# Will this change to a Trainium2 kernel pass its check?

The kernel runs 3 model parts in a row (dinov, qwen, clip) on the 8 cores of one Trainium2 chip. It is written with Tile and Bass and kept as a source tree under src/, which a build step joins into one file. The check builds it, runs it in the instruction-level simulator with the race detector on, and compares the outputs with a reference. The source before the change passes.

## The change

~~~diff
--- a/src/clip/output.py
+++ b/src/clip/output.py
@@ -6,7 +6,7 @@
     nc, tc = k.nc, k.tc
     banks = [k.bank("t", [ch.own, 5 * P], BF16) for _ in range(2)]
     turned, copied = tc.alloc_semaphore(f"turned_{ch.name}"), tc.alloc_semaphore(f"copied_{ch.name}")
-    done = {(turned, 2): [], (copied, 2): [y[:], xb[:], *(ps[:] for ps in banks)]}
+    done = {(turned, 2): [k.t["ident"][:]], (copied, 2): [y[:], xb[:], *(ps[:] for ps in banks)]}
     with tc.tile_critical(name=f"turn_{ch.name}", done=done):
         for half, ps in enumerate(banks):
             for i in range(5):
--- a/src/common/exchange.py
+++ b/src/common/exchange.py
@@ -3,8 +3,8 @@
 from src.common.cores import ALL_ENGINES, ARMS, CROSS_DIE, die_of, engine_count, EVERYONE, Here, SAME_DIE
 from src.common.names import ENG, N_CORES
 class _Read:
-    def __init__(self, kind, sem, count, sources):
-        self.kind, self.sem, self.count, self.sources = kind, sem, count, sources
+    def __init__(self, kind, sem, counts, sources):
+        self.kind, self.sem, self.counts, self.sources = kind, sem, counts, sources
 def arrivals(transfers):
     counts = [0] * N_CORES
     for core in range(N_CORES):
@@ -43,19 +43,28 @@
         ]
         if not tiles and kind is None:
             chosen = self._reading[: len(self._reading) - left]
+        wait = lambda read, core: self.cc.wait_inc(
+            read.sem, read.counts[core], acquire_for_writing=read.sources, block_collective=True
+        )
+        uneven = [r for r in chosen if len(set(r.counts)) > 1]
         for read in chosen:
-            self.cc.wait_inc(read.sem, read.count, acquire_for_writing=read.sources, block_collective=True)
-            self._settled.append(read.sem)
+            if read not in uneven:
+                wait(read, 0)
+        for arm in self.tc.SwitchCoreId([ENG.Pool], n=ARMS) if uneven else ():
+            for read in uneven:
+                if read.counts[Here(arm).core]:
+                    wait(read, Here(arm).core)
+        self._settled += [r.sem for r in chosen]
         self._reading = [r for r in self._reading if r not in chosen]
-    def _local(self, kind, count, sources):
+    def _local(self, kind, counts, sources):
         if self._limit is not None:
             self.settle(left=self._limit - 1)
-        read = _Read(kind, self._settled.pop(0) if self._settled else self._free.pop(0), count, sources)
+        read = _Read(kind, self._settled.pop(0) if self._settled else self._free.pop(0), counts, sources)
         self._reading.append(read)
         return read.sem
     def _broadcast(self, kind, dst, src, **pattern):
         sem = self._arrival(kind)
-        local = self._local(kind, self.nc.gpsimd.remote_dma_broadcast_local_sem_inc, [src])
+        local = self._local(kind, [self.nc.gpsimd.remote_dma_broadcast_local_sem_inc] * N_CORES, [src])
         inc = self.cc.remote_dma_broadcast_einops(dst, src, remote_sem=sem, local_sem=local, **pattern)
         self.cc.wait_inc(sem, inc, acquire=[dst])
     def gather(self, kind, dst, src):
@@ -70,8 +79,8 @@
             self.cc.wait_entry_barrier(synchronizes=[])
     def send(self, kind, transfers, landing, sources, wait=True):
         sem, counts = self._arrival(kind), arrivals(transfers)
-        reads = {sum(engine_count(mask) for mask, _ in transfers(core)) for core in range(N_CORES)}
-        local = self._local(kind, *reads, sources) if len(reads) == 1 else None
+        reads = [sum(engine_count(mask) for mask, _ in transfers(core)) for core in range(N_CORES)]
+        local = self._local(kind, reads, sources)
         own_wait = wait and len(set(counts)) > 1
         for arm in self.tc.SwitchCoreId([ENG.Pool], n=ARMS):
             here = Here(arm)
@@ -100,19 +109,20 @@
         self.send(kind, transfers, [buf[:, 1:4, :]], [buf[:, 0, :]])
     def to_rank0(self, *parts, engines=(ENG.SP,)):
         sems = [self._arrival(part.kind) for part in parts]
+        masks = [0] + [ALL_ENGINES if die_of(core) == 0 else CROSS_DIE for core in range(1, N_CORES)]
+        counts = [engine_count(mask) for mask in masks]
+        reads = [self._local(part.kind, counts, [part.src]) for part in parts]
         for arm in self.tc.SwitchCoreId([ENG.Pool, *engines], n=ARMS):
             here = Here(arm)
             if here.core == 0:
                 self.cc.wait_entry_barrier(synchronizes=[])
                 for part in parts:
                     part.own()
-            for sem, part in zip(sems, parts):
+            for sem, read, part in zip(sems, reads, parts):
                 if here.core:
-                    mask = ALL_ENGINES if die_of(here.core) == 0 else CROSS_DIE
-                    self._issue(here, [(mask, [(part.place(here.core), part.src, [0])])], sem)
+                    self._issue(here, [(masks[here.core], [(part.place(here.core), part.src, [0])])], sem, read)
                 else:
-                    count = 3 * engine_count(ALL_ENGINES) + 4 * engine_count(CROSS_DIE)
-                    self.cc.wait_inc(sem, count, acquire=[part.landing])
+                    self.cc.wait_inc(sem, sum(counts), acquire=[part.landing])
                     part.store()
 class RowsPart:
     def __init__(self, kind, landing, place, src, store, own=lambda: None):
--- a/src/dinov/kernel.py
+++ b/src/dinov/kernel.py
@@ -55,7 +55,8 @@
     k.rows = [pool.tile([TG, G, n * P], BF16, name=f"rows{c}") for c, (_, n, _) in enumerate(OUT_CHUNKS)]
     k.next_input = next_input
     shared = [k.h2all, k.hid_got, k.x2h, *(t[:, :] for t in k.landing), *k.next_input.tiles]
-    k.exchange.open(shared, G + NFC + 2 + len(OUT_CHUNKS) + READS, READS, alternate=True)
+    pairs = G + NFC + 1
+    k.exchange.open(shared, 2 * pairs + 1 + 3 * len(OUT_CHUNKS), alternate=True)
 def mlp_stages(k, got_all, next_input):
     tc = k.tc
     k.stream.next(BEHIND_ATTENTION, after=got_all)
--- a/src/qwen/plans.py
+++ b/src/qwen/plans.py
@@ -1,4 +1,4 @@
-FIRST_LOADS = 8
+FIRST_LOADS = 3 + 8
 FIRST = """
 O W9 W1 A.xt A.gb A.sq W1 CA A.ga W1 A.dg W1 A.sp V0 A.kp A.vp A.tb A.kb A.kB A.rm
 A.kc A.kr B.xt W1 A.vm W1 A.vb B.sq A.kk A.qb1 A.rs A.q00 B.gb A.qB1 W2 B.ga B.dg
--- a/src/qwen/schedule.py
+++ b/src/qwen/schedule.py
@@ -152,7 +152,7 @@
     k.orow = k.scratch.at(k.scratch.PT, [OWN, D], BF16, "orow")
     a, b = (Finish(k, x) for x in range(2))
     k.next_input = next_input
-    k.ex.open([k.hall[0], *k.obuf, *k.next_input.tiles], 24)
+    k.ex.open([k.hall[0], *k.obuf, *k.next_input.tiles], 28)
     groups = ((0, 4), (4, 7), (7, 10), (10, 12))
     received = k.recv
     def reduce_last_of_a():
--- a/src/schedule.py
+++ b/src/schedule.py
@@ -7,7 +7,7 @@
 from src.qwen.schedule import last_mlp, run_layers
 def ahead_of_qwen(dinov, qwen):
     load = lambda count=1: dinov.stream.next(count, after=dinov.last_matmul, under_way=2)
-    return {5: lambda: prepare(qwen)} | {i: load for i in range(6, 17)}
+    return {3: lambda: prepare(qwen)} | {i: load for i in range(4, 12)}
 def run_program(program, ins, outs):
     dinov, qwen, clip = Dinov(program, ins["dinov"], outs[0]), Qwen(program, ins["qwen"], outs[1]), Clip(program, ins["clip"], outs[2])
     for loads in (dinov_loads(dinov), qwen_loads(qwen), clip_loads(clip)):
~~~

## Review

The change alters src/common/exchange.py most: local semaphores now cover uneven sends and to_rank0. This opens the file in its old state to see how semaphores are taken, settled and reused. Which lines set _free, _settled and _limit?

~~~text
$ cat -n src/common/exchange.py | sed -n '1,80p'
1	import contextlib
2	from concourse import bass
3	from src.common.cores import ALL_ENGINES, ARMS, CROSS_DIE, die_of, engine_count, EVERYONE, Here, SAME_DIE
4	from src.common.names import ENG, N_CORES
5	class _Read:
6	    def __init__(self, kind, sem, count, sources):
7	        self.kind, self.sem, self.count, self.sources = kind, sem, count, sources
8	def arrivals(transfers):
9	    counts = [0] * N_CORES
10	    for core in range(N_CORES):
11	        for mask, pieces in transfers(core):
12	            for to in {t for _, _, targets in pieces for t in targets}:
13	                counts[to] += engine_count(mask)
14	    return counts
15	class Exchange:
16	    def __init__(self, tc):
17	        self.tc, self.nc = tc, tc.nc
18	        self._block = contextlib.ExitStack()
19	        self.cc = None
20	    def open(self, landing, sems, reads=None, alternate=False):
21	        self.close()
22	        landing = [t if isinstance(t, bass.AP) else t[:] for t in landing]
23	        block = self.tc.collective(
24	            replica_groups=EVERYONE, shared_outs=landing, sems=sems, alternate_barrier_sems=alternate
25	        )
26	        self.cc = self._block.enter_context(block)
27	        self._free, self._kinds, self._reading, self._limit = list(self.cc.sems), {}, [], reads
28	        self._due, self._settled = {}, []
29	    def close(self):
30	        if self.cc is not None:
31	            self.settle()
32	            self._block.close()
33	            self.cc = None
34	    def _arrival(self, kind):
35	        if kind not in self._kinds:
36	            self._kinds[kind] = self._free.pop(0)
37	        return self._kinds[kind]
38	    def settle(self, *tiles, kind=None, left=0):
39	        names = {t[:].tensor.name for t in tiles}
40	        chosen = [
41	            r for r in self._reading
42	            if (names and any(s.tensor.name in names for s in r.sources)) or (kind is not None and r.kind == kind)
43	        ]
44	        if not tiles and kind is None:
45	            chosen = self._reading[: len(self._reading) - left]
46	        for read in chosen:
47	            self.cc.wait_inc(read.sem, read.count, acquire_for_writing=read.sources, block_collective=True)
48	            self._settled.append(read.sem)
49	        self._reading = [r for r in self._reading if r not in chosen]
50	    def _local(self, kind, count, sources):
51	        if self._limit is not None:
52	            self.settle(left=self._limit - 1)
53	        read = _Read(kind, self._settled.pop(0) if self._settled else self._free.pop(0), count, sources)
54	        self._reading.append(read)
55	        return read.sem
56	    def _broadcast(self, kind, dst, src, **pattern):
57	        sem = self._arrival(kind)
58	        local = self._local(kind, self.nc.gpsimd.remote_dma_broadcast_local_sem_inc, [src])
59	        inc = self.cc.remote_dma_broadcast_einops(dst, src, remote_sem=sem, local_sem=local, **pattern)
60	        self.cc.wait_inc(sem, inc, acquire=[dst])
61	    def gather(self, kind, dst, src):
62	        self._broadcast(kind, dst, src, repeat="R p f -> S p R f")
63	    def scatter(self, kind, dst, src):
64	        self._broadcast(kind, dst, src, rearrange="R p S f -> S p R f")
65	    def _issue(self, core_here, transfers, sem, local=None):
66	        transfers = [core_here.transfer(mask, pieces, sem) for mask, pieces in transfers]
67	        if transfers:
68	            self.cc.remote_dma_fused(transfers, local_sem=local)
69	        else:
70	            self.cc.wait_entry_barrier(synchronizes=[])
71	    def send(self, kind, transfers, landing, sources, wait=True):
72	        sem, counts = self._arrival(kind), arrivals(transfers)
73	        reads = {sum(engine_count(mask) for mask, _ in transfers(core)) for core in range(N_CORES)}
74	        local = self._local(kind, *reads, sources) if len(reads) == 1 else None
75	        own_wait = wait and len(set(counts)) > 1
76	        for arm in self.tc.SwitchCoreId([ENG.Pool], n=ARMS):
77	            here = Here(arm)
78	            self._issue(here, transfers(here.core), sem, local)
79	            if own_wait and counts[here.core]:
80	                self.cc.wait_inc(sem, counts[here.core], acquire=landing)
~~~

The answer: open sets _free from cc.sems, _limit from reads, and _settled to an empty list; _local reuses settled semaphores before free ones. Hazards to follow: too few semaphores in _free, unsettled sources at close. The class Exchange in exchange.py has open, settle, gather, scatter and send among its methods. This looks for the users over the whole of src/. Which lines call open, send, settle, to_rank0, gather, scatter and close, and with which kinds?

~~~text
$ grep -rnE '(ex|exchange)\.(open|close|send|settle|to_rank0|gather|scatter|[a-z_0-9]+)\(' src
src/qwen/first.py:122:        self.k.ex.spread(f"kv{self.x}", self.kv.rearrange("p d c t -> p d (c t)"))
src/qwen/schedule.py:155:    k.ex.open([k.hall[0], *k.obuf, *k.next_input.tiles], 24)
src/qwen/finish.py:20:            k.ex.settle(k.orow)
src/qwen/finish.py:43:        k.ex.to_rank0(RowsPart(kind, buf, lambda core: buf[:, core - 1, :], src, store, own))
src/qwen/attention.py:48:        k.ex.settle(k.hs)
src/qwen/attention.py:66:        k.ex.gather("late", k.late_all[:], k.late[:])
src/qwen/attention.py:81:        self.k.ex.swap("h", (self.h_peer, self.h_own))
src/qwen/attention.py:95:        self.k.ex.settle(self.k.kv)
src/qwen/attention.py:120:        self.k.ex.spread(f"kv{self.x}", self.kv.rearrange("p d c t -> p d (c t)"))
src/qwen/attention.py:237:            k.ex.settle(k.ysend)
src/qwen/attention.py:241:        k.ex.swap(f"y{x}{h}", (k.yrecv[x][:, cols], k.ysend[:, cols]))
src/qwen/ffn.py:7:    k.ex.gather(kind, k.hall[x][:, :, cols], flat[:, cols])
src/qwen/ffn.py:137:            k.ex.settle(k.send)
src/qwen/ffn.py:169:    k.ex.scatter(kind, k.recv[:, :, c0:c1], k.send[:, :, c0:c1])
src/qwen/entry.py:55:    k.ex.open([k.kv, k.hp, *k.yrecv, *k.hall, k.late_all, k.recv], 30)
src/common/handover.py:13:        self.exchange.send(name, transfers, [], sources, wait=False)
src/common/handover.py:15:        self.exchange.arrived(name, [t[:] for t in tiles or self.tiles])
src/clip/main.py:111:    k.exchange.close()
src/clip/norm.py:59:    k.exchange.settle(kind=("h", ch.name))
src/clip/attention.py:60:        k.exchange.settle(kind=("k", l - 1, ch.name))
src/clip/attention.py:80:        k.exchange.settle(kind=("v", l - 1, ch.name))
src/clip/attention.py:234:    k.exchange.settle(kind=("part", ch.name))
src/clip/comms.py:15:    k.exchange.send(("h", ch.name), lambda core: [(ALL_ENGINES, [(own(core), own(core), mates(core))])], [h[:]], [h[:]])
src/clip/comms.py:21:    k.exchange.send(("part", ch.name), transfers, [dst[:]], [src[:]])
src/clip/comms.py:31:    k.exchange.swap(("kv"[which], l, ch.name), *moves, flip=GROUP, landing=landing)
src/clip/comms.py:41:    k.exchange.send(("out", ch.name), transfers, landing, [src[:]])
src/clip/comms.py:48:    k.exchange.open(landing, 21 + READS, READS, alternate=True)
src/dinov/mlp.py:47:    k.exchange.swap(f"hid{f0}", *parts)
src/dinov/mlp.py:50:    k.exchange.swap("x2", (k.x2h[:, 1], lambda core: halves[:, 1 - core % 2, :, :]))
src/dinov/mlp.py:128:    k.exchange.to_rank0(RowsPart(f"rows{c}", whole, at, mine[:], store))
src/dinov/qkv.py:68:        self.k.exchange.swap(f"h{self.c}", (self.k.h_peer[self.c][:], self.k.h_own[self.c][:]))
src/dinov/oproj.py:100:    k.exchange.swap(f"h2{g}", (k.h2[G + g][:], k.h2[g][:]))
src/dinov/kernel.py:15:    k.exchange.open([k.h, k.gotA, k.gotB], NC + 2 + READS, READS, alternate=True)
src/dinov/kernel.py:44:    k.exchange.scatter("gotA", k.gotA[:], by_owner(k.mixA))
src/dinov/kernel.py:45:    k.exchange.scatter("gotB", k.gotB[0:E], by_owner(k.mixB))
src/dinov/kernel.py:58:    k.exchange.open(shared, G + NFC + 2 + len(OUT_CHUNKS) + READS, READS, alternate=True)
~~~

The change also moves FIRST_LOADS from 8 to 3 + 8 and the keys of ahead_of_qwen. Which lines of src/ use FIRST_LOADS, ahead_of_qwen, under_way and the stream's next, so that the order of the loads can be followed?

~~~text
$ grep -rnE 'FIRST_LOADS|ahead_of_qwen|under_way|stream\.next|prepare\(' src
src/qwen/prologue.py:116:def prepare(k):
src/qwen/schedule.py:10:from src.qwen.plans import BESIDE, FIRST, FIRST_B, FIRST_LOADS, LAST_COLUMNS, LOADS, REDUCES
src/qwen/schedule.py:110:    load = {"L": lambda: k.stream.next(after=k.last_matmul)}
src/qwen/schedule.py:120:        "O": lambda: k.stream.next(FIRST_LOADS), "CA": lambda: make_rope_tables(k, 0),
src/qwen/schedule.py:166:    steps["L"] = lambda: k.stream.next(after=k.last_matmul, under_way=2)
src/qwen/plans.py:1:FIRST_LOADS = 8
src/qwen/ffn.py:114:                    k.stream.next(loads, after=k.last_matmul)
src/schedule.py:8:def ahead_of_qwen(dinov, qwen):
src/schedule.py:9:    load = lambda count=1: dinov.stream.next(count, after=dinov.last_matmul, under_way=2)
src/schedule.py:10:    return {5: lambda: prepare(qwen)} | {i: load for i in range(6, 17)}
src/schedule.py:18:    down_stages(dinov, ahead_of_qwen(dinov, qwen))
src/common/stream.py:3:    def __init__(self, name, make, parts, under_way=None):
src/common/stream.py:4:        self.name, self.make, self.parts, self.under_way = name, make, parts, under_way
src/common/stream.py:13:    def next(self, count=1, after=None, under_way=None):
src/common/stream.py:19:            limit = under_way or load.under_way
src/common/weights.py:11:    def load(self, block, name, i, under_way=None):
src/common/weights.py:18:        return Load(f"{name} {block} {i}", make, lambda tile: self.parts(block, name, piece, tile), under_way)
src/common/weights.py:19:    def loads(self, block, *names, columns=None, under_way=None):
src/common/weights.py:21:            self.load(block, name, i, under_way)
src/clip/weights.py:36:        out += k.w.loads(l, "w_k", "w_v", "w_q", under_way=DEPTH["qkv"][l])
src/clip/weights.py:39:            out += k.w.loads(l, f"w_{name}", under_way=DEPTH[name][l])
src/clip/weights.py:43:    k.stream.next(count, after=max(due, key=lambda m: m[0])[1] if due else None)
src/dinov/loads.py:49:    block = lambda c, way: k.w.loads(0, "w_gate", "w_up", columns=(c * FC, FC), under_way=way)
src/dinov/loads.py:60:            for load in k.w.loads(0, name, columns=(c * FC, FC), under_way=late[i])
src/dinov/qkv.py:101:        k.stream.next(FIRST)
src/dinov/qkv.py:118:        k.stream.next(SECOND, after=scaled)
src/dinov/qkv.py:168:        k.stream.next(after=k.chunk_stored)
src/dinov/qkv.py:247:    k.stream.next(BESIDE_ATTENTION, after=k.chunk_stored)
src/dinov/kernel.py:61:    k.stream.next(BEHIND_ATTENTION, after=got_all)
src/dinov/kernel.py:63:    start_loads = lambda after: k.stream.next(BEHIND_LN2, after=after)
src/dinov/kernel.py:64:    after_wo = lambda: k.stream.next(3)
src/dinov/kernel.py:77:                k.stream.next()
~~~

The grep for the users of the exchange showed to_rank0 at line 128 of src/dinov/mlp.py. This reads send_rows there. Which sends and tiles follow, and how many semaphores does one chunk take?

~~~text
$ cat -n src/dinov/mlp.py | sed -n '108,150p'
108	    side = (core % 2) ^ part
109	    return TH * side + TL * (core // 2)
110	def send_rows(k, c, turned):
111	    nc = k.nc
112	    m0, n, part = OUT_CHUNKS[c]
113	    mine = k.rows[c]
114	    nc.vector.tensor_copy(mine[:], turned)
115	    held = lambda core: [(first_row(core, part) + g * TG, mine[:, g, :]) for g in range(G)]
116	    cols = lambda core: slice((core % 2) * DH + m0 * P, (core % 2) * DH + (m0 + n) * P)
117	    k.next_input.send("x", held, cols, [mine[:]])
118	    whole = k.landing[c][:, :]
119	    at = lambda core: whole.rearrange("(s p) n -> p s n", p=TG)[:, first_row(core, part) // TG :][:, 0:G, :]
120	    nc.scalar.dma_start(out=at(0), in_=mine[:])
121	    def store():
122	        step = TH * D + (DH if part == 0 else -DH)
123	        out = bass.AP(k.out[:, :].tensor, part * DH + m0 * P, [[D, TH], [step, 2], [1, n * P]])
124	        inst = nc.sync.dma_start(out=out, in_=whole.rearrange("(h r) n -> r h n", h=2))
125	        for earlier in k.stores:
126	            k.tc.declare_no_dep(inst.ins, earlier.ins, reason="disjoint parts of the output")
127	        k.stores.append(inst)
128	    k.exchange.to_rank0(RowsPart(f"rows{c}", whole, at, mine[:], store))
~~~

One chunk takes the shared arrival x, a local semaphore for its handover send, an arrival for its rows kind and a local one for to_rank0. This reads src/dinov/kernel.py around both opens. Which sends fall in the second block, and where do the sources lie?

~~~text
$ cat -n src/dinov/kernel.py | sed -n '1,80p'
1	from src.common.names import BF16, ENG, F32, P
2	from src.dinov.attention import attention_section, RING, UB, VW
3	from src.dinov.config import D, E, FT, G, H, HD, KH, KT, NT, R, T, TG, TL
4	from src.dinov.guard import exact_attention
5	from src.dinov.loads import BEHIND_ATTENTION, BEHIND_LN2, FPC, load_list, make_weights, NC, NFC
6	from src.dinov.mlp import gate_up_tile, make_residual, mlp_down, OUT_CHUNKS, send_hidden, send_residual, SPLIT
7	from src.dinov.oproj import oproj_ln2_gate_up
8	from src.dinov.qkv import ln1_and_qk
9	def attention_tiles(k, pool):
10	    k.h = pool.tile([P, NT, KT, P], BF16, name="h")
11	    half = k.h[:, NC - 1, :, :].rearrange("p (two j) n -> p two (j n)", two=2)
12	    half = [half[:, i, :].rearrange("p (j n) -> p j n", n=E) for i in range(2)]
13	    k.h_own = [k.h[:, c, :, :] for c in range(NC - 1)] + [half[0]]
14	    k.h_peer = [k.h[:, NC + c, :, :] for c in range(NC - 1)] + [half[1]]
15	    k.exchange.open([k.h, k.gotA, k.gotB], NC + 2 + READS, READS, alternate=True)
16	    k.w_qkv = pool.tile([P, KT, 3 * HD], BF16, name="w_qkv")
17	    k.q01, k.k01, k.qk2, k.kq2 = (pool.tile([P, T], BF16, name=n) for n in ("q01", "k01", "qk2", "kq2"))
18	    k.v = pool.tile([P, NT, H, VW], BF16, name="v")
19	    k.mix = pool.tile([P, NT, H, E], BF16, name="mix")
20	    k.mixA = pool.tile([P, T], BF16, name="mixA")
21	    k.mixB = pool.tile([E, T], BF16, name="mixB")
22	    k.inv = pool.tile([P, 2 * NT], F32, name="inv")
23	    k.own_x = pool.tile([TG, G, D], BF16, name="own_x")
24	    k.ls_row = pool.tile([P, D], BF16, name="ls_row")
25	    k.mix_exact = pool.tile([P, H * NT, E], BF16, name="mix_exact")
26	    k.nc.gpsimd.memset(k.mix_exact[:], 0.0)
27	    k.nc.gpsimd.memset(k.v[:, :, :, E:VW], 1.0)
28	def attention_stages(k):
29	    nc = k.nc
30	    attention_tiles(k, k.arena.segment("dinov.att"))
31	    xpool = k.arena.segment("dinov.x_in")
32	    k.xt = [xpool.tile([P, D], BF16, name=f"xt{c}") for c in range(NC)]
33	    k.ln1_row = xpool.tile([1, 2, D], BF16, name="ln1_row")
34	    k.bias_row = xpool.tile([1, 3, HD], BF16, name="bias_row")
35	    ln1_and_qk(k)
36	    exp_pool, ps = k.arena.segment("dinov.exps"), k.arena.banks("dinov.att")
37	    k.exp_ring = [exp_pool.tile([P, 2, UB * P], BF16, name=f"exp{i}") for i in range(RING)]
38	    k.score_ps = [ps.tile([P, 2, 512], F32, name=f"score{i}") for i in range(2)]
39	    k.acc_ps = ps.tile([P, 3, 512], F32, name="acc")
40	    k.side_ps = ps.tile([P, 512], F32, name="side")
41	    exact_attention(k, exp_pool)
42	    attention_section(k)
43	    by_owner = lambda mix: mix[:].rearrange("p (s t) -> p s t", s=R)
44	    k.exchange.scatter("gotA", k.gotA[:], by_owner(k.mixA))
45	    k.exchange.scatter("gotB", k.gotB[0:E], by_owner(k.mixB))
46	    return nc.vector.tensor_copy(k.gotB[E:P, 0::2, :], k.gotB[0:E, 1::2, :])
47	READS = 4
48	def open_mlp(k, next_input):
49	    pool = k.arena.segment("dinov.late")
50	    k.h2all = pool.tile([P, 2 * G, KT, TG], BF16, name="h2all")
51	    k.h2 = [k.h2all[:, s, :, :] for s in range(2 * G)]
52	    k.hid, k.hid_got = (pool.tile([P, 2, FT, TL], BF16, name=n) for n in ("hid", "hid_got"))
53	    k.x2h = pool.tile([P, 2, KH, TL], F32, name="x2h")
54	    k.landing = [k.nc.dram_tensor(f"landing{c}", [T, n * P], BF16) for c, (_, n, _) in enumerate(OUT_CHUNKS)]
55	    k.rows = [pool.tile([TG, G, n * P], BF16, name=f"rows{c}") for c, (_, n, _) in enumerate(OUT_CHUNKS)]
56	    k.next_input = next_input
57	    shared = [k.h2all, k.hid_got, k.x2h, *(t[:, :] for t in k.landing), *k.next_input.tiles]
58	    k.exchange.open(shared, G + NFC + 2 + len(OUT_CHUNKS) + READS, READS, alternate=True)
59	def mlp_stages(k, got_all, next_input):
60	    tc = k.tc
61	    k.stream.next(BEHIND_ATTENTION, after=got_all)
62	    open_mlp(k, next_input)
63	    start_loads = lambda after: k.stream.next(BEHIND_LN2, after=after)
64	    after_wo = lambda: k.stream.next(3)
65	    ln_pool, gpool, ps = k.arena.segment("dinov.ln2"), k.arena.segment("dinov.gate"), k.arena.banks("dinov.mlp")
66	    with tc.manual_schedule(engines={ENG.PE, ENG.Activation, ENG.DVE, ENG.SP}):
67	        oproj_ln2_gate_up(k, ln_pool, gpool, ps, start_loads, after_wo)
68	        for f in range(SPLIT, FT):
69	            i = 2 * (f % 4)
70	            accs = [ps.tile([P, 512], F32, name=f"b{b}") for b in (i, i + 1)]
71	            gate_up_tile(k, f, [0, 1, 2, 3], gpool, accs)
72	            if f % FPC == FPC - 1:
73	                send_hidden(k, f + 1 - FPC, f + 1)
74	            if f == FT - 2:
75	                make_residual(k)
76	            if f == SPLIT:
77	                k.stream.next()
78	                send_residual(k)
79	def down_stages(k, beside):
80	    with k.tc.manual_schedule(engines={ENG.PE, ENG.Activation, ENG.DVE, ENG.SP}):
~~~

The second block has the sends h2, hid, x2, the handover x and the rows; it opened with READS as limit, and the change drops the limit. The eleven loads at 6 to 16 become eight at 4 to 11 and the other three move to FIRST_LOADS. This reads src/qwen/entry.py. Where does Qwen open its exchange relative to its first tiles, and what closes the old block?

~~~text
$ cat -n src/qwen/entry.py | sed -n '1,75p'
1	from src.common.handover import HandOver
2	from src.common.names import BF16, F32, N_CORES, P
3	from src.qwen.config import CHUNK, D, HCOLS, KT, OCOLS, OWN, PAIR
4	from src.qwen.helpers import Banks
5	from src.qwen.weights import load_list, make_weights
6	def qwen_spec() -> dict[str, tuple]:
7	    everyone = ("core_a", "core_b", "hbm")
8	    return {
9	        "w_q": (None, None, "hbm"),
10	        "b_q": (None, "hbm"),
11	        "w_k": (None, None, "hbm"),
12	        "b_k": (None, "hbm"),
13	        "w_v": (None, None, "hbm"),
14	        "b_v": (None, "hbm"),
15	        "w_o": (None, "hbm", None),
16	        "w_gate": (None, None, everyone),
17	        "w_up": (None, None, everyone),
18	        "w_down": (None, everyone, None),
19	    }
20	class Qwen:
21	    def __init__(self, program, ins, out):
22	        self.tc, self.nc, self.ins, self.out = program.tc, program.tc.nc, ins, out
23	        self.arena, self.stream, self.ex = program.arena, program.stream, program.exchange
24	def qwen_input(program):
25	    rows = program.arena.segment("qwen.x_in").tile([PAIR, 2, D], BF16, name="xrow")
26	    wanted = [
27	        (x * CHUNK + (core ^ b) * OWN, rows[b * OWN : (b + 1) * OWN, x, :], [core])
28	        for core in range(N_CORES) for x in range(2) for b in range(2)
29	    ]
30	    return HandOver(program.exchange, wanted, [rows])
31	def qwen_loads(k):
32	    k.w = make_weights(k)
33	    return load_list(k.w)
34	def start_qwen(k, handed):
35	    k.xrow = [handed.tiles[0][:, x, :] for x in range(2)]
36	    k.obuf = [k.nc.dram_tensor(f"obuf{x}", [OWN, 7 * D], BF16).ap() for x in range(2)]
37	    state, landing = k.arena.segment("qwen.state"), k.arena.segment("qwen.landing")
38	    k.work1, k.work, k.small = (k.arena.segment(f"qwen.{name}") for name in ("work1", "work", "small"))
39	    k.banks = Banks(k.arena)
40	    k.xt = [state.tile([P, KT, OWN], F32, name=f"xt{x}") for x in range(2)]
41	    k.hp = state.tile([P, 2, 2, KT, OWN], BF16, name="hp")
42	    k.kv = state.tile([P, 2, 4, 2, PAIR], BF16, name="kv")
43	    k.vb = state.tile([P, 2 * CHUNK], BF16, name="vb")
44	    k.vt = state.tile([P, 5, P], BF16, name="vt")
45	    k.qt = [state.tile([P, HCOLS + 8], BF16, name=f"qt{x}") for x in range(2)]
46	    k.mix = state.tile([P, HCOLS], BF16, name="mix")
47	    k.ysend = state.tile([P, OCOLS], BF16, name="ysend")
48	    k.yrecv = [state.tile([P, OCOLS], BF16, name=f"yrecv{x}") for x in range(2)]
49	    k.hs = state.tile([P, KT, OWN], BF16, name="hs")
50	    k.hall = [landing.tile([P, N_CORES, OCOLS], BF16, name=f"hall{x}") for x in range(2)]
51	    k.late = state.tile([P, OWN], F32, name="late")
52	    k.late_all = state.tile([P, N_CORES, OWN], F32, name="late_all")
53	    k.recv = landing.tile([P, N_CORES, OCOLS], BF16, name="recv")
54	    handed.arrived("x")
55	    k.ex.open([k.kv, k.hp, *k.yrecv, *k.hall, k.late_all, k.recv], 30)
56	    for x in range(2):
57	        k.nc.vector.memset(k.qt[x][:], 0.0)
~~~

start_qwen places its tiles, waits for the arrival of x at line 54 and opens anew at line 55, on the same program.exchange; so the DINO reads settle at that close. Hazard now: writes traced before the close over unsettled sources. Which lines of src/ place the segments and slots in memory?

~~~text
$ grep -rnE 'dinov\.late|dinov\.ln2|dinov\.gate|dinov\.down|qwen\.x_in|qwen\.state|class Arena|qwen\.landing|qwen\.work1|qwen\.small|qwen\.tables|clip\.x_in' src
src/qwen/entry.py:25:    rows = program.arena.segment("qwen.x_in").tile([PAIR, 2, D], BF16, name="xrow")
src/qwen/entry.py:37:    state, landing = k.arena.segment("qwen.state"), k.arena.segment("qwen.landing")
src/common/arena.py:51:class Arena:
src/clip/main.py:69:    segment = program.arena.segment("clip.x_in")
src/dinov/kernel.py:49:    pool = k.arena.segment("dinov.late")
src/dinov/kernel.py:65:    ln_pool, gpool, ps = k.arena.segment("dinov.ln2"), k.arena.segment("dinov.gate"), k.arena.banks("dinov.mlp")
src/dinov/kernel.py:81:        ps = k.arena.banks("dinov.down")
src/memory.py:43:    "dinov.down": {"down": range(5), "turned": (5, 6)},
~~~

The grep pointed to src/memory.py and to src/common/arena.py for placement. This reads src/memory.py. At which byte ranges do the late segment of DINO, the segments of Qwen and the slots of weights lie, and which of them share bytes?

~~~text
$ cat -n src/memory.py | sed -n '1,75p'
1	def stack(at, end, /, **sizes):
2	    out = {}
3	    for name, size in sizes.items():
4	        out[name] = ((at, at + size),)
5	        at += size
6	    assert at <= end, f"{at - end} bytes too many"
7	    return out
8	def segments(layer, bufs=(), **ranges):
9	    bufs = dict(bufs)
10	    return {f"{layer}.{name}": (tuple(r), bufs.get(name, 1)) for name, r in ranges.items()}
11	TOP = 212832
12	SEGMENTS = (
13	    segments("dinov", **stack(0, 15488, const=15488))
14	    | segments("dinov", w_raw=[(15488, 24704)], w_raw_v=[(27776, 32384)], w_hidden=[(15488, 64640), (110208, 159360)])
15	    | segments("dinov", w_o=[(TOP - 36864, TOP)], w_down=[(TOP - 36864, TOP), (15488, 27776)])
16	    | segments("dinov", (("ln1_chunk", 2),), **stack(64640, TOP - 36864, att=75104, x_in=22656, ln1=6912, ln1_chunk=6464))
17	    | segments("dinov", **stack(139744, TOP - 36864, exps=33952))
18	    | segments("dinov", (("gate", 3),), late=[(64640, 103040)], **stack(159360, 168288, ln2=5472, gate=3456))
19	    | segments("dinov", (("final", 3),), final=[(103040, 103904)])
20	    | segments(
21	        "qwen", (("work", 2), ("small", 2)),
22	        landing=[(0, 15360), (205152, TOP)],
23	        w_down=[(169504, 175648), (15360, 27648), (160288, 169504)],
24	        w_first=[(27776, 52352)],
25	        **stack(52352, 169504, scratch=18240, state=21024, work=10240, small=2176, w_att=43008, const=7488, work1=5760, start=9216),
26	        x_in=[(169504, 175648)],
27	        w_second=[(175968, 205152)],
28	    )
29	    | segments(
30	        "clip", (("temp", 2),),
31	        keep=[(0, 27776), (147040, 175968), (201568, TOP), (96256, 104032)],
32	        w_up=[(27776, 53376)],
33	        temp=[(53376, 96256)],
34	        **stack(104032, 147040, x_in=7680, w_att=28160, loads=7168),
35	        w_down=[(175968, 201568)],
36	        start=[(175968, 183648)],
37	    )
38	)
39	BANKS = {
40	    "dinov.ln1": {"turned0": 0, "turned1": 1, "q01": (2, 3), "k01": (4, 5), "qk2": (6, 7)},
41	    "dinov.att": {"score0": 0, "score1": 2, "acc": 4, "side": 7},
42	    "dinov.mlp": {f"b{i}": i for i in range(8)},
43	    "dinov.down": {"down": range(5), "turned": (5, 6)},
44	    "clip": {"mm": range(3), "s": (3, 4), "t": (5, 6), "warm": 7},
45	}
~~~

src/memory.py puts the late segment at 64640 to 103040, w_att of Qwen at 104032 to 147040, w_first at 27776 to 52352 and start at 160288 to 169504. qwen.scratch lies at 52352 to 70592, which overlaps h2all at the head of the late segment from 64640, an unsettled source. Hazard: writes of prepare over it. This reads prepare in src/qwen/prologue.py. Which tiles does it place in scratch?

~~~text
$ cat -n src/qwen/prologue.py | sed -n '66,145p'
66	    for j, name in enumerate(_VECTORS[i]):
67	        r = sum(rows[:j])
68	        src = k.ins[name][:, :].rearrange("l (k p) -> (l k) p", p=P)
69	        parts.append((t[r : r + rows[j], :], src))
70	    k.stream.start(t, lambda _: parts, k.nc.sync)
71	def transpose_vectors(k, i):
72	    nc, rows = k.nc, k.vrow[i].shape[0]
73	    ps = k.banks.take([P, rows], BF16, f"ps_vec{i}")
74	    nc.tensor.transpose(ps[:], k.vrow[i][:], k.ident[0:rows, 0:rows])
75	    vec = k.const.tile([P, rows], F32, name=f"vec{i}")
76	    nc.vector.tensor_copy(vec[:], ps[:])
77	    k.banks.give(ps)
78	    c = 0
79	    for name in _VECTORS[i]:
80	        n = _VECTOR_ROWS[name]
81	        setattr(k, name, [vec[:, c + n * layer : c + n * (layer + 1)] for layer in range(LAYERS)])
82	        c += LAYERS * n
83	def make_rope_tables(k, x):
84	    nc = k.nc
85	    ps = k.banks.take([P, 2, PAIR], BF16, f"ps_cs{x}")
86	    for t, h, b in itertools.product(range(2), repeat=3):
87	        nc.tensor.transpose(
88	            ps[h * 64 : (h + 1) * 64, t, b * OWN : (b + 1) * OWN],
89	            k.cs_rows[:, t, x, b, :], k.ident[0:OWN, 0:OWN],
90	        )
91	    nc.vector.tensor_copy(k.cs[:, :, x, :], ps[:])
92	    nc.vector.tensor_scalar(
93	        k.cs[64:P, 1, x, :], k.cs[64:P, 1, x, :], -1.0, None, op0=ALU.mult
94	    )
95	    k.banks.give(ps)
96	def make_masks(k):
97	    nc = k.nc
98	    k.mask = k.const.tile([P, 2, 2 * CHUNK], BF16, name="mask")
99	    nc.gpsimd.memset(k.mask[:, :, 0:CHUNK], 0.0)
100	    for v in range(2):
101	        m = k.mask[:, v, CHUNK:].rearrange("p (i j) -> p i j", j=OWN)
102	        nc.gpsimd.tensor_copy(m, bcast_last(k.blk[:, v, :], OWN))
103	        nc.gpsimd.tensor_tensor(
104	            m[:, 0:2, :], m[:, 0:2, :], k.tri[:, v, :].rearrange("p (i j) -> p i j", j=OWN),
105	            op=ALU.add,
106	        )
107	def warm_up(k, n):
108	    nc = k.nc
109	    if not hasattr(k, "zeros"):
110	        k.zeros = k.const.tile([P, 512], BF16, name="zeros")
111	        nc.vector.memset(k.zeros[:], 0.0)
112	    ps = k.banks.take([P, 512], F32, "ps_warm")
113	    for _ in range(n):
114	        nc.tensor.matmul(ps[:], k.zeros[:, 0:P], k.zeros[:], start=True, stop=True)
115	    k.banks.give(ps)
116	def prepare(k):
117	    k.const, k.start, k.scratch = (
118	        k.arena.segment("qwen.const"), k.arena.segment("qwen.start"), Scratch(k.arena.segment("qwen.scratch"))
119	    )
120	    k.nc.scalar.preload_act_table_set("natural_log_exp_and_others")
121	    k.vrow = {}
122	    k.junk = k.start.tile([PAIR, D], BF16, name="junk")
123	    k.eps = k.const.tile([P, 1], F32, name="eps")
124	    k.cs = k.const.tile([P, 2, 2, PAIR], BF16, name="cs")
125	    k.gain0 = k.const.tile([P, KT], BF16, name="gain0")
126	    k.nc.vector.memset(k.eps[:], EPS)
127	    gain = k.ins["g_a"][0].rearrange("(p k) -> p k", k=KT)
128	    k.stream.start(k.gain0, lambda tile: [(tile[:], gain)], k.nc.sync)
129	    load_vectors(k, 0)
130	    load_vectors(k, 1)
131	    load_tables(k)
132	    make_identity(k)
133	    make_matrices(k)
~~~

The listed lines of prepare place tiles in const and start, but line 131 calls load_tables, whose body is not listed; whether it writes in scratch, over h2all, stays open. This reads src/qwen/finish.py, where line 20 settles orow and line 43 calls to_rank0. Does that settle now meet the uneven read of rows, and in which order?

~~~text
$ cat -n src/qwen/finish.py | sed -n '1,70p'
1	from src.common.exchange import RowsPart
2	from src.common.names import ALU, BF16, F32, N_CORES, P
3	from src.qwen.config import CHUNK, KT, NEXT_D, OWN
4	class Finish:
5	    def __init__(self, k, x):
6	        self.k, self.x = k, x
7	        self.xb = k.work1.tile([P, KT, OWN], BF16, name=f"xb{x}", tag=("sq", "xg")[x])
8	    def round_off(self, m0, m1):
9	        self.k.nc.vector.tensor_copy(
10	            self.xb[:, m0:m1, :], self.k.xt[self.x][:, m0:m1, :]
11	        )
12	    def rows(self, m0, m1):
13	        k, nc = self.k, self.k.nc
14	        ps = k.banks.take([OWN, 4 * P], BF16, "ps_rows")
15	        for m in range(m0, m1):
16	            nc.tensor.transpose(
17	                ps[:, (m - m0) * P : (m - m0 + 1) * P], self.xb[:, m, :], k.ident[:]
18	            )
19	        if self.x and m0 == 0:
20	            k.ex.settle(k.orow)
21	        nc.scalar.copy(k.orow[:, m0 * P : m1 * P], ps[:, 0 : (m1 - m0) * P])
22	        k.banks.give(ps)
23	    def sum_up(self, m0, m1):
24	        k, nc, cols = self.k, self.k.nc, (m1 - m0) * OWN
25	        ps = k.banks.take([P, cols], F32, f"ps_last{m0}")
26	        for r in range(N_CORES):
27	            nc.tensor.matmul(
28	                ps[:], k.ident[:], k.recv[:, r, m0 * OWN : m1 * OWN],
29	                start=r == 0, stop=r == N_CORES - 1,
30	            )
31	        nc.vector.tensor_tensor(
32	            self.xb[:, m0:m1, :], k.xt[self.x][:, m0:m1, :],
33	            ps[:].rearrange("p (m t) -> p m t", t=OWN), op=ALU.add,
34	        )
35	        k.banks.give(ps)
36	    def store(self, kind, m0, m1):
37	        k, x, c0, c1 = self.k, self.x, m0 * P, m1 * P
38	        buf = k.obuf[x][:, 7 * c0 : 7 * c1].rearrange("p (r n) -> p r n", r=7)
39	        src = k.orow[:, c0:c1]
40	        out = k.out[x * CHUNK : (x + 1) * CHUNK, c0:c1].rearrange("(r p) n -> p r n", p=OWN)
41	        own = lambda: k.nc.sync.dma_start(out=out[:, 0, :], in_=src)
42	        store = lambda: k.nc.sync.dma_start(out=out[:, 1:, :], in_=buf)
43	        k.ex.to_rank0(RowsPart(kind, buf, lambda core: buf[:, core - 1, :], src, store, own))
44	    def hand_on(self, m0, m1):
45	        k, x, cols = self.k, self.x, slice(m0 * P, min(m1 * P, NEXT_D))
46	        src = k.orow[:, cols]
47	        held = lambda core: [(x * CHUNK + core * OWN, src)]
48	        k.next_input.send(f"x{x}", held, lambda core: cols, [src])
~~~

settle at finish.py line 20 now waits for every unsettled read of orow by the handover and rows sends, before the scalar copy of line 21 rewrites orow. Hazard: the 28 semaphores of the last Qwen block. This reads last_mlp in src/qwen/schedule.py. How many sends stand in that block?

~~~text
$ cat -n src/qwen/schedule.py | sed -n '138,216p'
138	        merge(FIRST_B, LOADS[0], REDUCES, LAST_COLUMNS), sections=((4, 8),), ahead=3,
139	        first=4,
140	    )
141	    mlp(
142	        k, 0, 1,
143	        second_attention(0) | early(0, 1) | load,
144	        merge(BESIDE, LOADS[1], REDUCES),
145	    )
146	    mlp(
147	        k, 1, 0,
148	        second_attention(1) | early(1, 0) | load,
149	        merge(BESIDE, LOADS[2], REDUCES, LAST_COLUMNS),
150	    )
151	def last_mlp(k, next_input, prepare_next):
152	    k.orow = k.scratch.at(k.scratch.PT, [OWN, D], BF16, "orow")
153	    a, b = (Finish(k, x) for x in range(2))
154	    k.next_input = next_input
155	    k.ex.open([k.hall[0], *k.obuf, *k.next_input.tiles], 24)
156	    groups = ((0, 4), (4, 7), (7, 10), (10, 12))
157	    received = k.recv
158	    def reduce_last_of_a():
159	        later, k.recv = k.recv, received
160	        reduce_down(k, 0, 8, 12)
161	        k.recv = later
162	    def send_a():
163	        a.hand_on(0, 12)
164	        a.store("a", 0, 12)
165	    steps = {"r2": reduce_last_of_a, "A": send_a, "N": prepare_next}
166	    steps["L"] = lambda: k.stream.next(after=k.last_matmul, under_way=2)
167	    for i in range(3):
168	        m0, m1 = 4 * i, 4 * i + 4
169	        steps[f"c{i}"] = lambda m0=m0, m1=m1: a.round_off(m0, m1)
170	        steps[f"a{i}"] = lambda m0=m0, m1=m1: a.rows(m0, m1)
171	    for i, (m0, m1) in enumerate(groups):
172	        steps[f"R{i}"] = lambda m0=m0, m1=m1: reduce_down(k, 1, m0, m1)
173	        steps[f"C{i}"] = lambda m0=m0, m1=m1: b.round_off(m0, m1)
174	        steps[f"b{i}"] = lambda m0=m0, m1=m1: b.rows(m0, m1)
175	        steps[f"y{i}"] = lambda m0=m0, m1=m1: b.sum_up(m0, m1)
176	        steps[f"B{i}"] = lambda i=i, m0=m0, m1=m1: b.store(f"b{i}", m0, m1)
177	        steps[f"H{i}"] = lambda m0=m0, m1=m1: b.hand_on(m0, m1)
178	    k.recv = k.hall[0]
179	    mlp(
180	        k, 1, 1, steps,
181	        {
182	            2: "r2 c0 c1", 4: "a0 c2", 6: "a1", 8: "a2 A", 9: "N", 25: "R0 C0", 26: "b0 H0 B0",
183	            28: "R1 C1", 29: "b1 H1 B1",
184	        } | {i: "L" for i in (10, 11, 12, 13, 14, 15, 16)},
185	        groups=groups, kinds=("d0", "d1", "d2", "d3"),
186	        sections=((2, 4), (4, 7)),
187	    )
188	    run(steps, "y2 b2 H2 y3 b3 B2 B3")
~~~

The last Qwen block takes 11 arrivals (x0, x1, a, b0 to b3, d0 to d3) and at most 13 local reads, 24 against 28. The DINO block asks 2 * pairs + 1 + 3 * len(OUT_CHUNKS). The earlier grep showed the stream's next in src/common/stream.py, while FIRST_LOADS becomes 11. Does stream.next order or refuse 11 loads in a row?

~~~text
$ cat -n src/common/stream.py | sed -n '1,60p'
1	from src.common.order import follow
2	class Load:
3	    def __init__(self, name, make, parts, under_way=None):
4	        self.name, self.make, self.parts, self.under_way = name, make, parts, under_way
5	class Stream:
6	    RING = 8
7	    def __init__(self, tc):
8	        self.tc, self.queue = tc, tc.nc.sync
9	        self._ring = [tc.alloc_semaphore(f"stream{i}") for i in range(self.RING)]
10	        self._todo, self.sections = [], []
11	    def give(self, loads):
12	        self._todo += loads
13	    def next(self, count=1, after=None, under_way=None):
14	        for i in range(count):
15	            load = self._todo.pop(0)
16	            section = self.start(load.make(), load.parts, queue=self.queue)
17	            if after is not None and i == 0:
18	                follow(self.tc, section, after, "keep bulk loads off the exchanges and off PE's instructions")
19	            limit = under_way or load.under_way
20	            if limit and limit <= len(self.sections):
21	                follow(self.tc, section, self.sections[-limit], "limit the loads under way")
22	            self.sections.append(section)
23	        return self.sections[-1]
24	    def start(self, tile, parts, queue):
25	        parts, sem = parts(tile), self._ring.pop(0)
26	        self._ring.append(sem)
27	        with self.tc.tile_critical(name="load", done={(sem, 16 * len(parts)): [tile[:]]}) as section:
28	            for out, in_ in parts:
29	                queue.dma_start(out=out, in_=in_).then_inc(sem, 16)
30	        return section
31	    def close(self):
32	        assert not self._todo, f"never started: {[load.name for load in self._todo]}"
~~~

stream.py refuses nothing at 11 loads: lines 25 and 26 rotate 8 semaphores, and without under_way the limit is the load's own. Hazard: the ninth load shares a semaphore with the first. Whether a load section waits on its ring semaphore stays open, as do the effect of listing ident and the hold on tiles placed early. The lines read show enough semaphores in the last Qwen block; that the late source bytes are kept until the close is likely, not shown. Does the changed kernel pass the check?

## Verdict

1. The change gives uneven sends and to_rank0 a local semaphore, waits per core in arms, drops the read limit of DINO's MLP block and moves loads.
2. Before, READS settled older reads. Now settle at the close guards them.
3. Counts: each core waits for its own masks; core 0 sends nothing in to_rank0 and skips.
4. Supply: DINO asks two per pair, one for x and three per chunk. Last Qwen block: 11 arrivals and at most 13 reads, below 28.
5. Overwrites: late sources lie at 64640 to 103040. The listed lines of prepare place tiles in const and start; load_tables, which it calls, was not listed. start_qwen opens, hence settles, before its first memset at line 57. finish.py line 20 settles orow before line 21. Whether the wait holds tiles placed earlier was not shown: open, likely covered.
6. Loads: 11 + 8 becomes 8 + 11, in the same list order. Eleven unpaced loads pass a ring of 8 semaphores; likely ordered by Tile, but open, and this weighs most.
7. The effect of listing ident under turned stays open.
8. No hazard is shown to fire; the kernel likely passes.

Forecast: passes.

## The check

~~~text
tile_stack_dinov_qwen_clip.py: 42 modules, 3820 lines
Relative error of output 0 in the simulator: 2.994e-03
Relative error of output 1 in the simulator: 6.162e-03
Relative error of output 2 in the simulator: 6.234e-03
1 passed
~~~

## What the pass rests on

The check printed 1 passed, with relative errors of 2.994e-03, 6.162e-03 and 6.234e-03. The waits for uneven reads take each core's own count, and core 0 sends no rows. This reads settle in the changed exchange.py. Which lines choose the count per arm?

~~~text
$ cat -n src/common/exchange.py | sed -n '36,92p'
36	            self._kinds[kind] = self._free.pop(0)
37	        return self._kinds[kind]
38	    def settle(self, *tiles, kind=None, left=0):
39	        names = {t[:].tensor.name for t in tiles}
40	        chosen = [
41	            r for r in self._reading
42	            if (names and any(s.tensor.name in names for s in r.sources)) or (kind is not None and r.kind == kind)
43	        ]
44	        if not tiles and kind is None:
45	            chosen = self._reading[: len(self._reading) - left]
46	        wait = lambda read, core: self.cc.wait_inc(
47	            read.sem, read.counts[core], acquire_for_writing=read.sources, block_collective=True
48	        )
49	        uneven = [r for r in chosen if len(set(r.counts)) > 1]
50	        for read in chosen:
51	            if read not in uneven:
52	                wait(read, 0)
53	        for arm in self.tc.SwitchCoreId([ENG.Pool], n=ARMS) if uneven else ():
54	            for read in uneven:
55	                if read.counts[Here(arm).core]:
56	                    wait(read, Here(arm).core)
57	        self._settled += [r.sem for r in chosen]
58	        self._reading = [r for r in self._reading if r not in chosen]
59	    def _local(self, kind, counts, sources):
60	        if self._limit is not None:
61	            self.settle(left=self._limit - 1)
62	        read = _Read(kind, self._settled.pop(0) if self._settled else self._free.pop(0), counts, sources)
63	        self._reading.append(read)
64	        return read.sem
65	    def _broadcast(self, kind, dst, src, **pattern):
66	        sem = self._arrival(kind)
67	        local = self._local(kind, [self.nc.gpsimd.remote_dma_broadcast_local_sem_inc] * N_CORES, [src])
68	        inc = self.cc.remote_dma_broadcast_einops(dst, src, remote_sem=sem, local_sem=local, **pattern)
69	        self.cc.wait_inc(sem, inc, acquire=[dst])
70	    def gather(self, kind, dst, src):
71	        self._broadcast(kind, dst, src, repeat="R p f -> S p R f")
72	    def scatter(self, kind, dst, src):
73	        self._broadcast(kind, dst, src, rearrange="R p S f -> S p R f")
74	    def _issue(self, core_here, transfers, sem, local=None):
75	        transfers = [core_here.transfer(mask, pieces, sem) for mask, pieces in transfers]
76	        if transfers:
77	            self.cc.remote_dma_fused(transfers, local_sem=local)
78	        else:
79	            self.cc.wait_entry_barrier(synchronizes=[])
80	    def send(self, kind, transfers, landing, sources, wait=True):
81	        sem, counts = self._arrival(kind), arrivals(transfers)
82	        reads = [sum(engine_count(mask) for mask, _ in transfers(core)) for core in range(N_CORES)]
83	        local = self._local(kind, reads, sources)
84	        own_wait = wait and len(set(counts)) > 1
85	        for arm in self.tc.SwitchCoreId([ENG.Pool], n=ARMS):
86	            here = Here(arm)
87	            self._issue(here, transfers(here.core), sem, local)
88	            if own_wait and counts[here.core]:
89	                self.cc.wait_inc(sem, counts[here.core], acquire=landing)
90	        if wait and not own_wait:
91	            self.cc.wait_inc(sem, counts[0], acquire=landing)
92	        if not wait:
~~~

Lines 53 to 56 of exchange.py wait in each arm for that core's own count. The patch gives all arms the largest count of the read, which core 0 cannot reach for its rows. Does the run then stop on Pool's wait?

Lines 53 to 56 of src/common/exchange.py let each core's Pool wait for the count that its own send adds to the local semaphore. In to_rank0 the counts are 0 on core 0, 16 on cores 1 to 3 and 8 on cores 4 to 7. With the largest count in all arms, core 0 waits for 16 though it sends nothing, and cores 4 to 7 wait for 16 though 8 arrive. Pool should wait for ever, likely first at the close of DINO's block.

~~~diff
--- a/src/common/exchange.py
+++ b/src/common/exchange.py
@@ -52,8 +52,7 @@
                 wait(read, 0)
         for arm in self.tc.SwitchCoreId([ENG.Pool], n=ARMS) if uneven else ():
             for read in uneven:
-                if read.counts[Here(arm).core]:
-                    wait(read, Here(arm).core)
+                wait(read, read.counts.index(max(read.counts)))
         self._settled += [r.sem for r in chosen]
         self._reading = [r for r in self._reading if r not in chosen]
     def _local(self, kind, counts, sources):
~~~

Likely a deadlock of the run: Pool should wait on a collective semaphore for a count that its core's sends do not supply, likely at the settle before Qwen's first open; the message should name a semaphore.

~~~text
tile_stack_dinov_qwen_clip.py: 42 modules, 3819 lines
E   concourse.bass_interp.DeadlockException: Deadlock detected!
Core 6 deadlocked waiting for Sem191 (DMAHOSTGEN2_88), sem=0 is_ge 16 in I-61284
Core 6 deadlocked waiting for Sem167 (PE_88), sem=2174 is_ge 2672 in I-47104
Core 6 deadlocked waiting for Sem134 (collective_17_88), sem=8 is_ge 16 in I-8694:  PL EventSemaphore wait:S[collective_17_88]>=16 wait:S[collective_18_88]>=16  layer=timed_kernel
Core 6 deadlocked waiting for Sem147 (collective_30_88), sem=0 is_ge 16 in I-61280
Core 6 deadlocked waiting for Sem165 (DVE_88), sem=196 is_ge 201 in I-10850
(cores stuck: [0, 1, 2, 3, 4, 5, 6, 7]; every core's waits and its program are in check.log)
1 failed
~~~

## Why

In src/common/exchange.py, sends whose counts differ between cores now get a local semaphore, and settle makes Pool wait, in each core's arm, for that core's own count where it is not 0. In to_rank0 the count is 0 on core 0, which gets no such wait, and elsewhere follows the mask, ALL_ENGINES or CROSS_DIE. The changed kernel passed. With the largest count in all arms the run deadlocked: on core 6, Pool ("PL") waited for collective_17_88 at 16 while it stood at 8. The message does not name the send; the runs do not isolate the settle of orow, the dropped read limit, the moved loads or the ident entry. In these runs, local-semaphore waits for the count that each core's own sends supply held; where counts differed, waiting for the largest on all cores deadlocked.

Read before the verdict: src/common/exchange.py:1-80, src/dinov/mlp.py:108-150, src/dinov/kernel.py:1-80, src/qwen/entry.py:1-75, src/memory.py:1-75, src/qwen/prologue.py:66-145, src/qwen/finish.py:1-70, src/qwen/schedule.py:138-216, src/common/stream.py:1-60.
